# Will this change to a Trainium2 kernel pass its check?

The kernel runs 3 model parts in a row (beit, qwen317, starcoder3) on the 8 cores of one Trainium2 chip. It is written with Tile and Bass and kept as a source tree under src/, which a build step joins into one file. The check builds it, runs it in the instruction-level simulator with the race detector on, and compares the outputs with a reference. The source before the change passes.

## The change

~~~diff
--- a/src/order/qwen.py
+++ b/src/order/qwen.py
@@ -19,9 +19,7 @@
     at = q_qkv.turn(k, at, 0)
     at = b_mlp.down(k, at, 0, 2, turned0, 2, (1,))
     at = q_attn.score(k, at, 0, n)
-    n = at.n
     at = q_qkv.product(k, at, 1, 9)
-    stream.issue(k, star.loads(k, 0, (s.pn, n + 1)), 2)
     n = at.n
     at = q_attn.turn(k, at, 0, u)
     turned1 = at.n
@@ -57,8 +55,10 @@
     return at, done, at.w - 1
 def mlp(k, at, attention_done, beit_down):
     nc, s = k.nc, k.s
-    stream.issue(k, star.loads(k, 1, attention_done), 3)
-    stream.issue(k, star.loads(k, 2, (s.pw, 2 * at.w)), 3)
+    stream.issue(k, qwen.loads(k, 4, ((s.got[13], 16),)), 5)
+    stream.issue(k, star.loads(k, 0, attention_done), 5)
+    stream.issue(k, star.loads(k, 1, None), 5)
+    stream.issue(k, star.loads(k, 2, (s.pw, 2 * at.w)), 5)
     step, turned = [at], []
     def turn(m, made):
         def stage():
@@ -81,9 +81,9 @@
     w = at.w
     for h in range(2):
         q_mlp.block(k, w, w, 1, 0, h, 14)
-    stream.issue(k, star.loads(k, 3, (s.pw, 2 * w + 2)), 4)
-    stream.issue(k, star.loads(k, 4, None), 4)
-    stream.issue(k, star.loads(k, 5, (s.pw, 2 * w + 4)), 4)
+    stream.issue(k, star.loads(k, 3, (s.pw, 2 * w + 2)), 6)
+    stream.issue(k, star.loads(k, 4, (s.sent[17], 16)), 6)
+    stream.issue(k, star.loads(k, 5, None), 6)
     norm.table(k)
     n = at.n
     step[0] = s_tok.arrive_sum(k, q_tok.leave(k, at, 0, 15), 0, n)
--- a/src/order/start.py
+++ b/src/order/start.py
@@ -23,6 +23,6 @@
     stream.issue(k, qwen.loads(k, 0))
     stream.issue(k, beit.mlp_loads(k))
     stream.issue(k, qwen.loads(k, 1), 4)
-    stream.issue(k, qwen.loads(k, 2), 2)
-    stream.issue(k, qwen.loads(k, 3, ((s.cp, 12), None)), 2)
+    stream.issue(k, qwen.loads(k, 2, ((s.got[30], 16),)), 5)
+    stream.issue(k, qwen.loads(k, 3, ((s.got[9], 16), (s.sent[10], 16), (s.cp, 12))), 6)
 
--- a/src/qwen317/plan.py
+++ b/src/qwen317/plan.py
@@ -37,11 +37,12 @@
         yield "qwgate0", half(0, "gate", 0), gates[1]
     elif part == 2:
         yield "qwgate1", half(0, "gate", 1), gates[0]
+    elif part == 3:
         for h in range(2):
             yield f"qwup{h}", half(1, "up", h), gates[h]
+        yield "qdown0", by_rows(t.qdown_w, ins["qwen317_w_down"], 0), gates[2]
     else:
-        for i in range(2):
-            yield f"qdown{i}", by_rows(t.qdown_w, ins["qwen317_w_down"], i), gates[i]
+        yield "qdown1", by_rows(t.qdown_w, ins["qwen317_w_down"], 1), gates[0]
 def small(k, eng):
     ins, t, sem = k.ins, k.t, k.s.vec2
     for i, n in enumerate(("cos", "sin")):
~~~

## Review

The diff moves some weight loads to other places in the issue order, changes gates and depths, and regroups the qwen loads from part 2 on in src/qwen317/plan.py. This first look reads that file: which tiles do the groups yield, and with which gates before the change?

~~~text
$ cat -n src/qwen317/plan.py | sed -n '1,60p'
1	from src.common import arena
2	from src.common.arena import stack
3	from src.common.stream import by_features, by_rows
4	from src.common.types import BF, F32
5	VECTORS = ("qwen317_g_a", "qwen317_g_m", "starcoder3_g_m", "starcoder3_b_m")
6	STARTS = (0, 16, 32, 56, 80)
7	A = arena.ACTS
8	ROWS = [
9	    *stack(4_160, 0, 9, ("qvec", [128, 80], BF), ("qvecf", [128, 80], F32), ("qms", [128, 2, 3], F32), ("qy", [128, 32, 16], BF)),
10	    *stack(arena.QWEN_W, 0, 3, ("qqkv_w", [128, 16, 512], BF), ("qo_w", [128, 2, 2048], BF)),
11	    *stack(arena.QWEN_W + 24_576, 0, 5, ("qgu_w", [128, 2, 16, 768], BF)),
12	    *stack(arena.QWEN_W + 73_728, 1, 5, ("qdown_w", [128, 6, 2048], BF)),
13	    *stack(arena.BEIT_W, 3, 3, ("qn", [128, 3, 128], F32), ("qsw", [128, 3, 128], F32), ("qv", [128, 3, 128], F32),
14	           ("qkt", [128, 3, 256], BF), ("qp", [128, 4, 256], BF)),
15	    *stack(A, 3, 3, ("qrot", [128, 2, 384], BF), ("qval", [128, 2, 128], BF), ("qpts", [128, 2, 512], BF), ("qmix", [128, 2, 256], BF)),
16	    *stack(arena.QWEN_W + 93_184, 0, 0, ("qgs", [128, 2, 2, 128], F32)),
17	    *stack(A + 62_720, 0, 3, ("qcg", [128, 2, 3, 128], F32), ("qsg", [128, 2, 3, 128], F32), ("qcs", [128, 2, 2, 64], BF), ("qg", [128, 2, 128], BF)),
18	    *stack(A + 62_720, 5, 9, ("qrows", [33, 3072], BF)),
19	    *stack(6_144, 2, 3, ("qz", [128, 256, 8], BF)),
20	    *stack(A + 42_752, 4, 5, ("qhall", [128, 256, 16], BF)),
21	    *stack(A + 50_944, 2, 5, ("qhs", [128, 32, 16], BF), ("qzs", [128, 32, 8], BF)),
22	    *stack(A + 52_480, 2, 6, ("qx", [128, 32, 16], F32)),
23	    *stack(A + 16_384, 3, 6, ("qgot", [128, 2, 2048], BF)),
24	    *stack(A + 30_720, 3, 6, ("qpart0", [128, 2048], BF)),
25	    *stack(A + 6_144, 3, 6, ("qpart1", [128, 2048], BF)),
26	    *stack(arena.BEIT_W, 5, 5, ("qact", [128, 2, 768], F32), ("qhr", [128, 2, 768], BF), ("qhidt", [128, 2, 768], BF)),
27	]
28	def loads(k, part, gates=(None, None)):
29	    ins, t = k.ins, k.t
30	    half = lambda i, n, h: by_features(t.qgu_w[:, i, 8 * h:8 * h + 8, :], ins[f"qwen317_w_{n}"], h)
31	    if part == 0:
32	        for n, a, b in (("q", 0, 256), ("k", 256, 384), ("v", 384, 512)):
33	            w = ins[f"qwen317_w_{n}"].rearrange("(h p j) n -> h p j n", p=128, j=8)
34	            yield f"qw{n}", [(t.qqkv_w[:, 8 * h:8 * h + 8, a:b], w[h]) for h in range(2)], gates[0]
35	    elif part == 1:
36	        yield "qo_w", by_rows(t.qo_w, ins["qwen317_w_o"], 0) + by_rows(t.qo_w, ins["qwen317_w_o"], 1), gates[0]
37	        yield "qwgate0", half(0, "gate", 0), gates[1]
38	    elif part == 2:
39	        yield "qwgate1", half(0, "gate", 1), gates[0]
40	        for h in range(2):
41	            yield f"qwup{h}", half(1, "up", h), gates[h]
42	    else:
43	        for i in range(2):
44	            yield f"qdown{i}", by_rows(t.qdown_w, ins["qwen317_w_down"], i), gates[i]
45	def small(k, eng):
46	    ins, t, sem = k.ins, k.t, k.s.vec2
47	    for i, n in enumerate(("cos", "sin")):
48	        eng.dma_start(t.qcs[:, i], ins[f"qwen317_{n}"].rearrange("(m t) d -> t m d", t=128)).then_inc(sem, 16)
49	    for i, n in enumerate(("g_qn", "g_kn")):
50	        eng.dma_start(t.qg[:, i], ins[f"qwen317_{n}"][:].unsqueeze(0).to_broadcast([128, 128])).then_inc(sem, 16)
51	def vec(k, name):
52	    i = VECTORS.index(name)
53	    return k.t.qvecf[:, STARTS[i]:STARTS[i + 1]]
54	def part(k, m):
55	    return (k.t.qpart0, k.t.qpart1)[m]
~~~

The groups yield qqkv_w, qo_w, qgu_w and qdown_w pieces, each with its gate; how a gate is applied is not in those lines. Starting from stream.issue in the diff: where are stream.issue, the loads functions and the consumers that wait for a streamed piece?

~~~text
$ grep -rnE 'stream\.|def issue|def loads|def mlp_loads|qwup|qwgate|qdown|qgu_w|sloads' src
src/starcoder3/plan.py:24:def loads(k, part, gate):
src/qwen317/mlp.py:13:        landed(k, nc.tensor, *(("qwgate0", "qwgate1"), ("qwup0", "qwup1"))[i])
src/qwen317/mlp.py:15:    left, right = lambda j: t.qhall[:, m * 128:m * 128 + 128, j], lambda j: t.qgu_w[:, i, j, cols]
src/qwen317/mlp.py:40:        landed(k, nc.tensor, f"qdown{i}")
src/qwen317/mlp.py:42:                     lambda c, cols: t.qdown_w[:, c, base + cols.start:base + cols.stop], 6, part(k, m)[:, base:base + 1024], ((s.sent[sent], 16),),
src/qwen317/plan.py:11:    *stack(arena.QWEN_W + 24_576, 0, 5, ("qgu_w", [128, 2, 16, 768], BF)),
src/qwen317/plan.py:12:    *stack(arena.QWEN_W + 73_728, 1, 5, ("qdown_w", [128, 6, 2048], BF)),
src/qwen317/plan.py:28:def loads(k, part, gates=(None, None)):
src/qwen317/plan.py:30:    half = lambda i, n, h: by_features(t.qgu_w[:, i, 8 * h:8 * h + 8, :], ins[f"qwen317_w_{n}"], h)
src/qwen317/plan.py:37:        yield "qwgate0", half(0, "gate", 0), gates[1]
src/qwen317/plan.py:39:        yield "qwgate1", half(0, "gate", 1), gates[0]
src/qwen317/plan.py:41:            yield f"qwup{h}", half(1, "up", h), gates[h]
src/qwen317/plan.py:44:            yield f"qdown{i}", by_rows(t.qdown_w, ins["qwen317_w_down"], i), gates[i]
src/common/stream.py:2:def issue(k, loads, depth=LOADS):
src/order/qwen.py:24:    stream.issue(k, star.loads(k, 0, (s.pn, n + 1)), 2)
src/order/qwen.py:60:    stream.issue(k, star.loads(k, 1, attention_done), 3)
src/order/qwen.py:61:    stream.issue(k, star.loads(k, 2, (s.pw, 2 * at.w)), 3)
src/order/qwen.py:84:    stream.issue(k, star.loads(k, 3, (s.pw, 2 * w + 2)), 4)
src/order/qwen.py:85:    stream.issue(k, star.loads(k, 4, None), 4)
src/order/qwen.py:86:    stream.issue(k, star.loads(k, 5, (s.pw, 2 * w + 4)), 4)
src/order/start.py:7:    stream.issue(k, beit.loads(k, 0))
src/order/start.py:22:    stream.issue(k, beit.loads(k, 1))
src/order/start.py:23:    stream.issue(k, qwen.loads(k, 0))
src/order/start.py:24:    stream.issue(k, beit.mlp_loads(k))
src/order/start.py:25:    stream.issue(k, qwen.loads(k, 1), 4)
src/order/start.py:26:    stream.issue(k, qwen.loads(k, 2), 2)
src/order/start.py:27:    stream.issue(k, qwen.loads(k, 3, ((s.cp, 12), None)), 2)
src/beit/plan.py:32:def loads(k, part):
src/beit/plan.py:50:def mlp_loads(k):
~~~

The grep answered: issue is defined in src/common/stream.py line 2, and the callers sit in src/order/start.py lines 7 to 27 and src/order/qwen.py. This look from that line: what does the depth argument do, on which queue do loads run, and on which engine do the gates wait?

~~~text
$ cat -n src/common/stream.py | sed -n '1,50p'
1	from src.common.sems import LOADS
2	def issue(k, loads, depth=LOADS):
3	    nc, ring = k.nc, k.s.ld
4	    for name, dmas, gate in loads:
5	        if gate is not None:
6	            nc.sync.wait_ge(*gate)
7	        for dst, src in dmas:
8	            i = k.dmas
9	            if i >= depth:
10	                nc.sync.wait_ge(ring[(i - depth) % LOADS], 16 * ((i - depth) // LOADS + 1))
11	            nc.sync.dma_start(dst, src).then_inc(ring[i % LOADS], 16)
12	            k.dmas = i + 1
13	        k.load[name] = (k.dmas - min(len(dmas), LOADS), k.dmas)
14	def landed(k, eng, *names):
15	    for name in names:
16	        for i in range(*k.load[name]):
17	            eng.wait_ge(k.s.ld[i % LOADS], 16 * (i // LOADS + 1))
18	def by_features(dst, w, h):
19	    rows = w.rearrange("(h p j) n -> h j p n", p=128, j=8)
20	    return [(dst[:, j, :], rows[h, j]) for j in range(8)]
21	def by_rows(dst, w, block, to=None):
22	    part = lambda b: slice(1024 * b, 1024 * b + 1024)
23	    rows = w.rearrange("(c p) n -> c p n", p=128)
24	    return [(dst[:, c, part(block if to is None else to)], rows[c, :, part(block)]) for c in range(rows.shape[0])]
~~~

The grep placed star.loads at src/starcoder3/plan.py line 24, with calls from src/order/qwen.py lines 24 to 86. This look from that line: which tiles and addresses do starcoder3 parts 0 to 5 fill, which gate does each piece get, and which earlier tiles may share those bytes?

~~~text
$ cat -n src/starcoder3/plan.py | sed -n '1,50p'
1	from src.common import arena
2	from src.common.arena import stack
3	from src.common.stream import by_features, by_rows
4	from src.common.types import BF, F32
5	A, Q = arena.ACTS, arena.QWEN_W
6	ROWS = [
7	    *stack(14_848, 0, 9, ("srow", [1, 768], BF)),
8	    *stack(17_664, 0, 9, ("pick", [33, 32], BF)),
9	    *stack(Q, 4, 7, ("sup0_w", [128, 16, 768], BF)),
10	    *stack(arena.BEIT_W + 12_288, 5, 7, ("sup1_w", [128, 8, 768], BF)),
11	    *stack(Q + 24_576, 6, 7, *((f"sdown{i}_w", [128, 6, 1024], BF) for i in range(3))),
12	    *stack(A + 10_240, 5, 6, ("shall0", [128, 128, 24], BF)),
13	    *stack(A + 24_576, 5, 7, ("shall1", [128, 128, 24], BF)),
14	    *stack(A + 37_376, 5, 7, ("sx", [128, 32, 24], F32), ("shs", [128, 32, 24], BF)),
15	    *stack(Q + 86_016, 6, 7, ("shr", [128, 2, 768], BF)),
16	    *stack(A, 7, 7, ("spart", [128, 2, 3072], BF)),
17	    *stack(Q + 61_440, 6, 7, ("shidt", [128, 2, 768], BF)),
18	    *stack(A + 42_752, 7, 7, ("srows", [16, 6, 1024], BF)),
19	    *stack(Q + 73_728, 7, 7, ("sgot", [128, 2, 3072], BF)),
20	    *stack(arena.BEIT_W, 7, 7, *((f"sout{i}", [128, 1024 * n], BF) for i, n in enumerate((1, 2, 1, 1, 1)))),
21	]
22	PIECES = ((0, 1, 27), (1, 3, 28), (3, 4, 29), (4, 5, 32), (5, 6, 33))
23	UNDER_OUT = ("qact", "qhr", "qhidt", "qn", "qsw", "qv", "qkt", "qp", "bqkv_w", "bo_w", "bup_w", "bdown_w", "sup1_w")
24	def loads(k, part, gate):
25	    up, t = k.ins["starcoder3_w_up"], k.t
26	    if part < 2:
27	        chunks = [d for h in range(2) for d in by_features(t.sup0_w[:, 8 * h:8 * h + 8, :], up, h)]
28	        yield f"sup{part}", (chunks[:10], chunks[10:])[part], gate
29	    elif part == 2:
30	        yield "sup2", by_features(t.sup1_w, up, 2), gate
31	        yield "sbias", [(t.qrows[32:33, :], k.ins["starcoder3_b_down"][:].unsqueeze(0))], None
32	    else:
33	        i = part - 3
34	        yield f"sdown{i}", by_rows(getattr(t, f"sdown{i}_w"), k.ins["starcoder3_w_down"], i, 0), gate
35	def up_weight(k, j, cols):
36	    return k.t.sup0_w[:, j, cols] if j < 16 else k.t.sup1_w[:, j - 16, cols]
~~~

issue waits on nc.sync for a gate and then for DMA i-depth on ring slot (i-depth)%LOADS; sup0_w, sup1_w and sdown share BEIT_W and QWEN_W with earlier tiles. This look from both files: what is LOADS, and who sets or waits on cp, got, sent, pw and pn?

~~~text
$ grep -rnE 'LOADS =|LOADS,|s\.cp|\.got\b|s\.sent|QWEN_W =|BEIT_W =|ACTS =|BEIT_W,|def stack|\.pw\b|s\.pn' src
src/starcoder3/tokens.py:31:            nc.tensor.wait_ge(s.got[x_in], 16)
src/starcoder3/tokens.py:36:                nc.tensor.matmul(bank, t.sel[:], t.sgot[:, m, cols], start=False, stop=True).then_inc(s.pw, 1)
src/starcoder3/tokens.py:41:        (by_act if h else by_dve)(k, t.srows[:, 3 * m + i, half], wide(k, w)[:16, half], (s.pw, 2 * w + 1 + h), s.fw[w % 2])
src/starcoder3/mlp.py:13:        nc.tensor.wait_ge(s.got[x], 16)
src/starcoder3/mlp.py:21:    accumulate(k, bank, left, right, CHUNKS, t.srow[:, cols], first).then_inc(s.pw, 1)
src/starcoder3/mlp.py:22:    nc.scalar.wait_ge(s.pw, 2 * w + 1 + h)
src/starcoder3/plan.py:20:    *stack(arena.BEIT_W, 7, 7, *((f"sout{i}", [128, 1024 * n], BF) for i, n in enumerate((1, 2, 1, 1, 1)))),
src/qwen317/tokens.py:24:    nc.tensor.wait_ge(s.got[x], 16)
src/qwen317/tokens.py:27:    nc.vector.wait_ge(s.pn, n + 1)
src/qwen317/tokens.py:41:    nc.tensor.wait_ge(s.got[x_in], 16)
src/qwen317/tokens.py:43:    nc.vector.wait_ge(s.pn, n + 1)
src/qwen317/tables.py:8:    last.then_inc(s.cp, 1)
src/qwen317/tables.py:9:    nc.gpsimd.wait_ge(s.cp, 11)
src/qwen317/tables.py:18:    last.then_inc(s.cp, 1)
src/qwen317/mlp.py:12:        nc.tensor.wait_ge(s.got[x], 16)
src/qwen317/mlp.py:19:    accumulate(k, bank, left, right, 16, first=8 * (between is not None)).then_inc(s.pw, 1)
src/qwen317/mlp.py:21:        nc.scalar.wait_ge(s.pw, 2 * w + 1 + h)
src/qwen317/mlp.py:25:        nc.vector.wait_ge(s.pw, 2 * w + 1 + h)
src/qwen317/mlp.py:42:                     lambda c, cols: t.qdown_w[:, c, base + cols.start:base + cols.stop], 6, part(k, m)[:, base:base + 1024], ((s.sent[sent], 16),),
src/qwen317/plan.py:13:    *stack(arena.BEIT_W, 3, 3, ("qn", [128, 3, 128], F32), ("qsw", [128, 3, 128], F32), ("qv", [128, 3, 128], F32),
src/qwen317/plan.py:26:    *stack(arena.BEIT_W, 5, 5, ("qact", [128, 2, 768], F32), ("qhr", [128, 2, 768], BF), ("qhidt", [128, 2, 768], BF)),
src/qwen317/attention.py:11:    nc.tensor.wait_ge(s.cp, 6)
src/qwen317/attention.py:17:        nc.tensor.matmul(bank[:, m * 128:wd], t.ident[:], t.mask[:], start=False, stop=True).then_inc(s.pn, 1)
src/qwen317/attention.py:18:        peak(k, at.soft + e, bank[:, :wd], (s.pn, n + 1), (s.fn[n % 4], 1), p)
src/qwen317/attention.py:32:    last.then_inc(s.pn, 1)
src/qwen317/attention.py:33:    by_act(k, t.qpts[:, m, :256 * b], bank[:, :256 * b], (s.pn, n + 1), s.fn[n % 4])
src/qwen317/attention.py:43:    last.then_inc(s.pn, 1)
src/qwen317/attention.py:44:    by_act(k, t.qmix[:, m, :], narrow(k, n)[:, :256], (s.pn, n + 1), s.fn[n % 4])
src/qwen317/qkv.py:8:    nc.tensor.wait_ge(s.got[x], 16)
src/qwen317/qkv.py:11:    accumulate(k, narrow(k, n), lambda j: t.qz[:, m * 128:m * 128 + 128, j], lambda j: t.qqkv_w[:, j, :], 8).then_inc(s.pn, 1)
src/qwen317/qkv.py:12:    nc.scalar.wait_ge(s.pn, n + 1)
src/qwen317/qkv.py:31:    nc.vector.wait_ge(s.cp, 12)
src/qwen317/qkv.py:45:    by_dve(k, k.t.qkt[:, :, m * 128:m * 128 + 128], narrow16(k, n)[:, :384].rearrange("p (h q) -> p h q", h=3), (k.s.pn, n + 1), k.s.fn[n % 4])
src/schedule.py:16:        done |= {(k.s.got[24], 16): [getattr(t, n)[:] for n in star_plan.UNDER_OUT]}
src/schedule.py:17:        done |= {(k.s.got[19 + i], first.LANDED): [k.y[i][:, :]] for i in range(2)}
src/schedule.py:18:        done |= {(k.s.got[x], first.LANDED): [getattr(t, f"sout{i}")[:]] for i, (_, _, x) in enumerate(star_plan.PIECES)}
src/schedule.py:36:        nc.gpsimd.wait_ge(s.sent[x], first.SENT if x in (19, 20, 27, 28, 29, 32, 33) else 16)
src/common/first.py:19:            g.remote_dma(place(rank), source, remote_sem=s.got[x], local_sem=s.sent[x], pid=first.pnc, routing_id=arm.pa.rid, dma_engine_mask=ENGINES)
src/common/first.py:21:                g.sem_inc(s.got[x], LANDED)
src/common/norm.py:12:    nc.tensor.matmul(narrow(k, n)[:, :t], k.t.ones[:], k.t.nsum[:, o:o + t], start=True, stop=True).then_inc(s.pn, 1)
(105 lines in all)
~~~

The first grep listed mlp.py lines 13 to 42 as consumers of qwgate, qwup and qdown pieces. This look from it: in which order does the tensor engine use gate, up and down weights, and which semaphore sends and receipts bracket them?

~~~text
$ cat -n src/qwen317/mlp.py | sed -n '1,60p'
1	from src.common import project
2	from src.common.arena import wide
3	from src.common.matmul import accumulate, accumulate_begin
4	from src.common.stream import landed
5	from src.common.types import AF, OP
6	from src.qwen317.plan import part
7	def block(k, w, w_gate, m, i, h, x, between=None):
8	    nc, s, t = k.nc, k.s, k.t
9	    a, b = (0, 512, 768)[h:h + 2]
10	    bank, cols = wide(k, w)[:, a:b], slice(a, b)
11	    if h == 0:
12	        nc.tensor.wait_ge(s.got[x], 16)
13	        landed(k, nc.tensor, *(("qwgate0", "qwgate1"), ("qwup0", "qwup1"))[i])
14	        nc.tensor.wait_ge(s.fw[w % 2], 2 * (w // 2))
15	    left, right = lambda j: t.qhall[:, m * 128:m * 128 + 128, j], lambda j: t.qgu_w[:, i, j, cols]
16	    if between is not None:
17	        accumulate_begin(k, bank, left, right, 8)
18	        between()
19	    accumulate(k, bank, left, right, 16, first=8 * (between is not None)).then_inc(s.pw, 1)
20	    if i == 0:
21	        nc.scalar.wait_ge(s.pw, 2 * w + 1 + h)
22	        nc.scalar.activation(t.qact[:, m, cols], bank, AF.Silu).then_inc(s.fw[w % 2], 1)
23	    else:
24	        nc.vector.wait_ge(s.fw[w_gate % 2], 2 * (w_gate // 2) + 2)
25	        nc.vector.wait_ge(s.pw, 2 * w + 1 + h)
26	        nc.vector.tensor_tensor(t.qhr[:, m, cols], t.qact[:, m, cols], bank, op=OP.mult).then_inc(s.fw[w % 2], 1)
27	def turn(k, at, m, made, piece):
28	    project.turn(k, at.n, k.t.qhr[:, m, :], (range(4), range(4, 6))[piece], k.t.qhidt[:, m, :], (k.s.fw[made % 2], 2 * (made // 2) + 1 + piece))
29	    return at._replace(n=at.n + 1)
30	def down(k, at, m, made, turned, sent):
31	    nc, s, t = k.nc, k.s, k.t
32	    step = [at]
33	    def rest():
34	        n = step[0].n
35	        step[0] = turn(k, step[0], m, made, 1)
36	        nc.tensor.wait_ge(s.fn[n % 4], n // 4 + 1)
37	    nc.tensor.wait_ge(s.fn[turned % 4], turned // 4 + 1)
38	    for i in range(2):
39	        base = 1024 * i
40	        landed(k, nc.tensor, f"qdown{i}")
41	        project.down(k, at.w + i, lambda c: t.qhidt[:, m, c * 128:c * 128 + 128],
42	                     lambda c, cols: t.qdown_w[:, c, base + cols.start:base + cols.stop], 6, part(k, m)[:, base:base + 1024], ((s.sent[sent], 16),),
43	                     early=4 * (i == 0), between=rest)
44	    return step[0]._replace(w=at.w + 2)
~~~

The diff shows only parts of src/order/qwen.py, so the engine orders around the moved loads are unread. This look from its hunks: what stands on nc.sync and the tensor engine in attention and the first part of the mlp function?

~~~text
$ cat -n src/order/qwen.py | sed -n '1,80p'
1	from src.beit import mlp as b_mlp
2	from src.beit.config import REST
3	from src.common import exchange, norm, stream
4	from src.common.warm import warm
5	from src.qwen317 import attention as q_attn, mlp as q_mlp, plan as qwen, qkv as q_qkv, tokens as q_tok
6	from src.starcoder3 import plan as star, tokens as s_tok
7	def attention(k, at, turned0, turned4):
8	    nc, s = k.nc, k.s
9	    u = at.soft
10	    at = q_qkv.product(k, at, 0, 8)
11	    at = q_qkv.rotate(k, at, 0)
12	    at = b_mlp.down(k, at, 0, 2, turned0, 2, (0,))
13	    b_mlp.table(k)
14	    one = at.n
15	    at = b_mlp.up(k, at, 1, 4)
16	    b_mlp.activate(k, 3, one, turned4)
17	    norm.table(k)
18	    n = at.n
19	    at = q_qkv.turn(k, at, 0)
20	    at = b_mlp.down(k, at, 0, 2, turned0, 2, (1,))
21	    at = q_attn.score(k, at, 0, n)
22	    n = at.n
23	    at = q_qkv.product(k, at, 1, 9)
24	    stream.issue(k, star.loads(k, 0, (s.pn, n + 1)), 2)
25	    n = at.n
26	    at = q_attn.turn(k, at, 0, u)
27	    turned1 = at.n
28	    at = b_mlp.turn(k, at, 3, one)
29	    at = q_attn.mix(k, at, 0, n)
30	    n = at.n - 1
31	    at = q_qkv.rotate(k, at, 1)
32	    for eng in (nc.scalar, nc.vector):
33	        for x in (5, 6):
34	            eng.wait_ge(s.sent[x], 16)
35	    at = q_attn.project(k, at, 0, n, 10)
36	    at = b_mlp.down(k, at, 1, 3, turned1, 2, (0,))
37	    n = at.n
38	    at = q_qkv.turn(k, at, 1)
39	    at = b_mlp.down(k, at, 1, 3, turned1, 2, (1,))
40	    at = q_attn.score(k, at, 1, n)
41	    b_mlp.table(k)
42	    two = at.n
43	    at = b_mlp.up(k, at, 2, 31)
44	    b_mlp.activate(k, 4, two, turned0)
45	    norm.table(k)
46	    at = q_tok.enter_sum(k, at, 0, 10)
47	    n = at.n
48	    at = q_attn.turn(k, at, 1, u + 2)
49	    turned2 = at.n
50	    at = b_mlp.turn(k, at, 4, two)
51	    at = q_tok.enter_finish(k, at, 0, 13)
52	    at = q_attn.mix(k, at, 1, n)
53	    n = at.n - 1
54	    at = q_attn.project(k, at, 1, n, 11)
55	    done = (s.pw, 2 * at.w)
56	    at = b_mlp.down(k, at, 2, 4, turned2, 30)
57	    return at, done, at.w - 1
58	def mlp(k, at, attention_done, beit_down):
59	    nc, s = k.nc, k.s
60	    stream.issue(k, star.loads(k, 1, attention_done), 3)
61	    stream.issue(k, star.loads(k, 2, (s.pw, 2 * at.w)), 3)
62	    step, turned = [at], []
63	    def turn(m, made):
64	        def stage():
65	            turned.append(step[0].n)
66	            step[0] = q_mlp.turn(k, step[0], m, made, 0)
67	        return stage
68	    w = at.w
69	    for i in range(2):
70	        for h in range(2):
71	            q_mlp.block(k, w + i, w, 0, i, h, 13, turn(0, w + 1) if i and h else None)
72	            if (i, h) == (0, 0):
73	                step[0] = q_tok.enter_sum(k, step[0], 1, 11)
74	            if (i, h) == (0, 1):
75	                norm.table(k)
76	                step[0] = q_tok.enter_finish(k, step[0], 1, 14)
77	    at = q_mlp.down(k, step[0]._replace(w=w + 2), 0, w + 1, turned[0], 10)
78	    q_attn.send(k, 15, 0, (at.w - 2, at.w - 1))
79	    nc.gpsimd.wait_ge(s.got[15], 16)
80	    b_mlp.send(k, 12, REST, [beit_down])
~~~

Before DMA i, issue waits for DMA i-depth, so depth caps the outstanding DMAs; sdown1 lies over gate chunks 8 to 15 of qgu_w and sdown2 over up chunks 0 to 7. This look from the diff's third hunk: which tensor work and sends, such as sent[17], stand before sdown loads, and who still reads qgu_w?

~~~text
$ cat -n src/order/qwen.py | sed -n '78,125p'
78	    q_attn.send(k, 15, 0, (at.w - 2, at.w - 1))
79	    nc.gpsimd.wait_ge(s.got[15], 16)
80	    b_mlp.send(k, 12, REST, [beit_down])
81	    w = at.w
82	    for h in range(2):
83	        q_mlp.block(k, w, w, 1, 0, h, 14)
84	    stream.issue(k, star.loads(k, 3, (s.pw, 2 * w + 2)), 4)
85	    stream.issue(k, star.loads(k, 4, None), 4)
86	    stream.issue(k, star.loads(k, 5, (s.pw, 2 * w + 4)), 4)
87	    norm.table(k)
88	    n = at.n
89	    step[0] = s_tok.arrive_sum(k, q_tok.leave(k, at, 0, 15), 0, n)
90	    def center():
91	        step[0] = s_tok.arrive_center(k, step[0], 0)
92	    q_mlp.block(k, w + 1, w, 1, 1, 0, 14, center)
93	    step[0] = s_tok.arrive_finish(k, step[0], 0, 17)
94	    q_mlp.block(k, w + 1, w, 1, 1, 1, 14, turn(1, w + 1))
95	    at = q_mlp.down(k, step[0]._replace(w=w + 2), 1, w + 1, turned[1], 11)
96	    nc.gpsimd.wait_ge(s.sent[12], 16)
97	    q_attn.send(k, 16, 1, (at.w - 2, at.w - 1))
98	    nc.gpsimd.wait_ge(s.pw, 2 * at.w)
99	    exchange.grant(k, 1)
100	    return at
~~~

The grep did not show LOADS itself; stream.py line 1 imports it from src/common/sems.py. This look from that import: what is LOADS, and are got, sent, cp and the load ring separate semaphores or shared ones?

~~~text
$ cat -n src/common/sems.py | sed -n '1,60p'
1	from types import SimpleNamespace
2	LOADS = 10
3	EXCHANGES = 34
4	def take(tc):
5	    one = tc.alloc_semaphore
6	    many = lambda name, n: [one(f"{name}{i}") for i in range(n)]
7	    return SimpleNamespace(
8	        pw=one("pw"), pn=one("pn"),
9	        fw=many("fw", 2), fn=many("fn", 4),
10	        ld=many("ld", LOADS),
11	        vec=one("vec"), vec2=one("vec2"), own=one("own"),
12	        cp=one("cp"), cd=one("cd"),
13	        bs=one("bs"), bm=one("bm"), br=one("br"), bx=one("bx"), bw=one("bw"),
14	        sx=one("sx"), sr=one("sr"), sp=one("sp"),
15	        nd=one("nd"), na=one("na"),
16	        rd=one("rd"), ra=one("ra"),
17	        ga=one("ga"), gd=one("gd"),
18	        res=one("res"), res2=one("res2"),
19	        end=one("end"),
20	        got=many("got", EXCHANGES), sent=many("sent", EXCHANGES),
21	        credit=many("credit", 2), credit_sent=many("credit_sent", 2),
22	    )
~~~

The next open part is the exchange order behind got[30], got[9], got[13], sent[10] and sent[17]. This look from those gates in the diff: which lines send exchanges 30, 9, 10, 13 and 17, and which lines write or wait on nc.sync?

~~~text
$ grep -rnE 'send\(|nc\.sync|send_|exchange\.|gather\(|scatter\(|, (30|31|17|9|13)\)|sem_clear' src
src/starcoder3/tokens.py:24:    exchange.gather(k, x, spread((t.shall0, t.shall1)[m][:]), t.shs[:, own, :].rearrange("p (m t) c -> p m (t c)", t=16))
src/starcoder3/mlp.py:37:        exchange.scatter(k, x, t.sgot[:, m:m + 1, piece], t.spart[:, m:m + 1, piece])
src/qwen317/tokens.py:18:    exchange.gather(k, x, spread(t.qz[:])[:, m:m + 1], t.qzs[:, own, :].rearrange("p (m t) c -> p m (t c)", t=16))
src/qwen317/tokens.py:36:    exchange.gather(k, x, spread(t.qhall[:])[:, m:m + 1], t.qhs[:, own, :].rearrange("p (m t) c -> p m (t c)", t=16))
src/qwen317/attention.py:57:    send(k, x, m, (w, w + 1))
src/qwen317/attention.py:59:def send(k, x, m, ends):
src/qwen317/attention.py:62:    exchange.scatter(k, x, k.t.qgot[:, m:m + 1, :], part(k, m)[:].unsqueeze(1))
src/schedule.py:27:        with tc.If(nc.sync.partition_id() == 0):
src/schedule.py:29:                nc.sync.dma_start(outs[i][:, :], k.y[i][:, :])
src/schedule.py:32:                nc.sync.dma_start(outs[2][row:row + 128, col:col + 1024 * (b - a)], getattr(t, f"sout{i}")[:])
src/common/first.py:9:def send(k, sends):
src/common/stream.py:6:            nc.sync.wait_ge(*gate)
src/common/stream.py:10:                nc.sync.wait_ge(ring[(i - depth) % LOADS], 16 * ((i - depth) // LOADS + 1))
src/common/stream.py:11:            nc.sync.dma_start(dst, src).then_inc(ring[i % LOADS], 16)
src/common/exchange.py:1:def scatter(k, x, out, in_):
src/common/exchange.py:4:def gather(k, x, out, in_):
src/order/qwen.py:23:    at = q_qkv.product(k, at, 1, 9)
src/order/qwen.py:43:    at = b_mlp.up(k, at, 2, 31)
src/order/qwen.py:51:    at = q_tok.enter_finish(k, at, 0, 13)
src/order/qwen.py:56:    at = b_mlp.down(k, at, 2, 4, turned2, 30)
src/order/qwen.py:78:    q_attn.send(k, 15, 0, (at.w - 2, at.w - 1))
src/order/qwen.py:80:    b_mlp.send(k, 12, REST, [beit_down])
src/order/qwen.py:93:    step[0] = s_tok.arrive_finish(k, step[0], 0, 17)
src/order/qwen.py:97:    q_attn.send(k, 16, 1, (at.w - 2, at.w - 1))
src/order/qwen.py:99:    exchange.grant(k, 1)
src/order/star.py:24:    s_mlp.block(k, w, 0, 0, 17)
src/order/star.py:51:    first.send(k, [((), 19, first.rows_of(k.y[0]), t.brows[:]), ((), 20, first.rows_of(k.y[1]), t.qrows[:32, :2048]), s_tok.piece(k, 0, [gate])])
src/order/star.py:59:    first.send(k, [s_tok.piece(k, 1, [gate, gate2])])
src/order/star.py:67:    first.send(k, pieces)
src/order/front.py:13:    exchange.grant(k, 0)
src/order/front.py:20:            b_mlp.gather(k, x, tiles, step)
src/order/front.py:33:    b_attn.send(k, 30, (2,), ends[2])
src/order/front.py:61:    b_mlp.send(k, 5, (3,), (at.w - 1,))
src/order/front.py:65:    b_mlp.gather(k, 4, (0, 1), step)
src/order/front.py:69:    b_mlp.send(k, 6, (4,), (at.w - 1,))
src/order/front.py:77:    b_mlp.gather(k, 31, (2,), step)
src/beit/mlp.py:27:def gather(k, x, tiles, step):
src/beit/mlp.py:29:    exchange.gather(k, x, tiles_of(k, "bhall", tiles).rearrange("p (m r t) c -> p m r (t c)", r=8, t=16),
src/beit/mlp.py:55:def send(k, x, tiles, ends):
src/beit/mlp.py:58:    exchange.scatter(k, x, tiles_of(k, "bgot" if tiles[0] >= 3 else "blate", tiles), tiles_of(k, "bpart", tiles))
(44 lines in all)
~~~

LOADS is 10, semaphores are separate; line 93 of order/qwen.py passes 17 ahead of the last up block at line 94. Hazards: sdown2 over up chunks 0-7 still read by line 94; gates got[9], got[13], sent[10] stalling sync; ring depth 6 to 5. From line 93: what precedes send 17?

~~~text
$ cat -n src/starcoder3/tokens.py | sed -n '1,45p'
1	from src.common import exchange, first, norm
2	from src.common.arena import wide
3	from src.common.evac import by_act, by_dve
4	from src.common.types import OP
5	from src.qwen317.plan import vec
6	from src.qwen317.tokens import spread
7	from src.starcoder3.config import EPS, WIDTH
8	from src.starcoder3.plan import PIECES
9	def arrive_sum(k, at, m, n):
10	    nc, s, t = k.nc, k.s, k.t
11	    own = slice(16 * m, 16 * m + 16)
12	    nc.gpsimd.wait_ge(s.fn[n % 4], n // 4 + 1)
13	    nc.gpsimd.tensor_copy(t.sx[:, own, 16:], t.qy[:, own, :8]).then_inc(s.res, 1)
14	    nc.vector.tensor_copy(t.sx[:, own, :16], t.qy[:, own, :]).then_inc(s.nd, 1)
15	    nc.vector.wait_ge(s.res, m + 1)
16	    return norm.ln_sum(k, at._replace(dve=at.dve + 1), t.sx[:, own, :])
17	def arrive_center(k, at, m):
18	    return norm.ln_center(k, at, k.t.sx[:, 16 * m:16 * m + 16, :], WIDTH)
19	def arrive_finish(k, at, m, x):
20	    nc, s, t = k.nc, k.s, k.t
21	    own = slice(16 * m, 16 * m + 16)
22	    at = norm.ln_finish(k, at, vec(k, "starcoder3_g_m"), vec(k, "starcoder3_b_m"), WIDTH, EPS, t.shs[:, own, :])
23	    nc.gpsimd.wait_ge(s.nd, at.dve)
24	    exchange.gather(k, x, spread((t.shall0, t.shall1)[m][:]), t.shs[:, own, :].rearrange("p (m t) c -> p m (t c)", t=16))
25	    return at
26	def leave(k, at, m, i, x_in):
27	    nc, s, t, w = k.nc, k.s, k.t, at.w
28	    nc.tensor.wait_ge(s.fw[w % 2], 2 * (w // 2))
29	    for last in (False, True):
30	        if last:
31	            nc.tensor.wait_ge(s.got[x_in], 16)
32	        for h in range(2):
33	            bank = wide(k, w)[:16, 512 * h:512 * h + 512]
34	            cols = slice(1024 * i + 512 * h, 1024 * i + 512 * h + 512)
35	            if last:
36	                nc.tensor.matmul(bank, t.sel[:], t.sgot[:, m, cols], start=False, stop=True).then_inc(s.pw, 1)
37	            else:
38	                nc.tensor.matmul(bank, t.pick[:, 16 * m:16 * m + 16], t.qrows[:, cols], start=True, stop=False)
39	    for h in range(2):
40	        half = slice(512 * h, 512 * h + 512)
41	        (by_act if h else by_dve)(k, t.srows[:, 3 * m + i, half], wide(k, w)[:16, half], (s.pw, 2 * w + 1 + h), s.fw[w % 2])
42	    return at._replace(w=w + 1), (s.fw[w % 2], 2 * (w // 2) + 2)
43	def piece(k, i, gates):
44	    a, b, x = PIECES[i]
45	    return gates, x, first.tokens_of(getattr(k.t, f"sout{i}")), k.t.srows[:, a:b, :].rearrange("p i f -> p (i f)")
~~~

The send order of 17 decides whether line 94 is covered. The other side is placement, from the stack calls in both plan files: where do stack and the arena bases put tiles, and does any line there or in exchange.py add an ordering of its own?

~~~text
$ grep -rnE 'def (stack|scatter|gather|grant)|wait|ACTS|BEIT_W|QWEN_W|remote_dma|alloc|tile\(|dep|free|release|fence' src/common
src/common/first.py:18:                g.wait_ge(*gate)
src/common/first.py:19:            g.remote_dma(place(rank), source, remote_sem=s.got[x], local_sem=s.sent[x], pid=first.pnc, routing_id=arm.pa.rid, dma_engine_mask=ENGINES)
src/common/norm.py:10:    nc.tensor.wait_ge(s.fn[n % 4], n // 4)
src/common/norm.py:11:    nc.tensor.wait_ge(s.nd, step)
src/common/norm.py:16:    nc.scalar.wait_ge(s.pn, n + 1)
src/common/norm.py:18:    nc.scalar.wait_ge(s.fn[n % 4], n // 4 + 1)
src/common/norm.py:20:    nc.vector.wait_ge(s.na, at.norm + 1)
src/common/norm.py:24:    nc.vector.wait_ge(s.nd, at.dve)
src/common/norm.py:32:    nc.vector.wait_ge(s.pn, n + 1)
src/common/norm.py:34:    nc.vector.wait_ge(s.fn[n % 4], n // 4 + 1)
src/common/norm.py:36:    nc.vector.wait_ge(s.nd, q + 1)
src/common/norm.py:44:    nc.vector.wait_ge(s.nd, q)
src/common/norm.py:47:    nc.vector.wait_ge(s.nd, q + 1)
src/common/norm.py:49:    nc.vector.wait_ge(s.nd, q + 2)
src/common/norm.py:56:    nc.vector.wait_ge(s.nd, q)
src/common/norm.py:58:    nc.vector.wait_ge(s.nd, q + 1)
src/common/norm.py:70:    nc.vector.wait_ge(s.nd, q)
src/common/warm.py:4:    nc.tensor.wait_ge(s.fn[n % 4], n // 4)
src/common/arena.py:4:FIXED, BEIT_W, ACTS, QWEN_W = 0, 18_432, 43_008, 113_664
src/common/arena.py:5:def stack(offset, born, dies, *items):
src/common/arena.py:21:    return SimpleNamespace(**{name: nc.alloc_sbuf_tensor_at(name, shape, dtype, offset=base + at) for name, shape, dtype, at, *_ in rows})
src/common/gains.py:9:        nc.vector.wait_ge(s.ga, c + 1)
src/common/stream.py:2:def issue(k, loads, depth=LOADS):
src/common/stream.py:6:            nc.sync.wait_ge(*gate)
src/common/stream.py:9:            if i >= depth:
src/common/stream.py:10:                nc.sync.wait_ge(ring[(i - depth) % LOADS], 16 * ((i - depth) // LOADS + 1))
src/common/stream.py:17:            eng.wait_ge(k.s.ld[i % LOADS], 16 * (i // LOADS + 1))
src/common/project.py:5:    k.nc.tensor.wait_ge(*ready)
src/common/project.py:12:        nc.tensor.wait_ge(s.fw[w % 2], 2 * (w // 2))
src/common/project.py:21:            (nc.scalar if h else nc.vector).wait_ge(*gate)
src/common/evac.py:1:def by_act(k, out, bank, full, free):
src/common/evac.py:2:    k.nc.scalar.wait_ge(*full)
src/common/evac.py:3:    k.nc.scalar.copy(out, bank).then_inc(free, 1)
src/common/evac.py:4:def by_dve(k, out, bank, full, free):
src/common/evac.py:5:    k.nc.vector.wait_ge(*full)
src/common/evac.py:6:    k.nc.vector.tensor_copy(out, bank).then_inc(free, 1)
src/common/rows.py:5:    nc.tensor.wait_ge(*ready)
src/common/rows.py:8:        nc.tensor.wait_ge(s.fn[n % 4], n // 4)
src/common/consts.py:15:        nc.gpsimd.wait_ge(s.cp, 2 * i + 1)
src/common/consts.py:27:    nc.vector.wait_ge(s.cp, 2)
(55 lines in all)
~~~

Before send 17, gpsimd waits s.nd for norm work (tokens.py line 23); the block at line 94 of order/qwen.py comes later, and its matmuls raise pw to 2w+4. Fixed addresses carry no added guard in those lines. Still open: exact exchange order behind got[9], got[13] and sent[10], and ring reuse after depth drops from 6 to 5. Does the check report the sdown2 overlap?

## Verdict

1. The change replaces the gate (s.pw, 2w+4) of star part 5 by none; ahead of it on nc.sync stands (s.sent[17], 16).
2. Placement: sdown2_w lies at Q+24,576+2*12,288 = Q+49,152, for 12,288 bytes. qgu_w starts at Q+24,576 and each half takes 16*768*2 = 24,576, so sdown2_w covers up chunks 0 to 7 (both plan.py files). alloc_sbuf_tensor_at fixes the addresses.
3. Readers: line 94 of order/qwen.py runs the m=1 up block with h=1, reading columns 512 to 768 of all 16 chunks and raising pw to 2w+4. The old gate covered it.
4. Send 17 is issued in arrive_finish at line 93. On vector, the product of h=0 waits for pw 2w+3 (mlp.py line 25), so that half is covered. The h=1 matmuls follow line 93 on tensor, and nothing read makes send 17 wait for them. Depth 6 waits only for older loads.
5. sdown0 keeps 2w+2, which covers sdown1 over gate chunks 8 to 15. qgs at Q+93,184 stays behind cp 12 for both qdown halves. Parts 0 to 2 follow attention_done and pw 2*at.w.
6. Open: whether got[9], got[13] or sent[10] could block sync, and slot reuse after depth 6 to 5. Both weigh less: the old code also lowered depth, and the gated weights are likely used later.
7. The heaviest risk is step 4: the sdown2 write races with the h=1 reads.

Forecast: data race.

## The check

~~~text
tile_stack_beit_qwen317_starcoder3.py: 40 modules, 1470 lines
E   concourse.bass_interp.WorkerRaceCondition: Worker process crashed during simulation: 1 (exit code 1), 2 (exit code 1), 3 (exit code 1), 4 (exit code 1), 5 (exit code 1), 6 (exit code 1), 7 (exit code 1), 8 (exit code 1)
E   Worker 1 raised bass_rust.RaceCondition: Single-core race (core 0)
E   WRITE(timed_kernel/sdown2_w_185) without proper synchronization with prior op READ(timed_kernel/qgu_w_151) which is PE instruction #729, but this WRITE is only synchronized with PE instructions through #728. The current op is SDMA packets on HWDGE queue of SP (qSPDynamicHW) engines 0,1,2,3,4,5,6,7,8,9,10,11,12,13,14,15 (#114 on engine 0).
E   Prior Instruction I-2409 :  PE Matmult out=[dt.float32@psum_set+512:[[4096, 128], [1, 256]]] in=[dt.bfloat16@timed_kernel/qgu_w_151_set+12800:[[24576, 128], [1, 256]], dt.bfloat16@timed_kernel/qhall_169_set+2048:[[4096, 128], [16, 128]]] start_tensor_calc=True stop_tensor_calc=False tile_size=(128, 128) tile_position=(0, 0)  layer=timed_kernel
E   Current Instruction I-2308 :  SP DMACopy wait:S[ld8]>=176 out=[dt.bfloat16@timed_kernel/sdown2_w_185_set:[[6144, 128], [1, 1024]]] in=[dt.bfloat16@starcoder3_w_down_set+2048:[[3072, 128], [1, 1024]]] queue=qSPDynamicHW mode=Copy oob_is_err=True cce_op=AluOpType.bypass single_packet=False ant_dge_precooked=True  update:S[ld4]+=16 layer=timed_kernel
E   Prior READ AP: PhysicalAccessPattern(ap=[[24576, 128], [1, 256]], offset=12800, dtype=dt.bfloat16, dynamic_ap_info=None, memref='timed_kernel/qgu_w_151', memsetref='timed_kernel/qgu_w_151_set', shape_register=None, bass_ap=None)
E   Current WRITE AP: PhysicalAccessPattern(ap=[[6144, 128], [1, 1024]], offset=0, dtype=dt.bfloat16, dynamic_ap_info=None, memref='timed_kernel/sdown2_w_185', memsetref='timed_kernel/sdown2_w_185_set', shape_register=None, bass_ap=None)
E   Shadow view of prior READ:1109
E   Shadow view of current WRITE:1251
E   Prior Instruction Traceback:
E     File "test_sim_stack_beit_qwen317_starcoder3.py", line 1161, in test_tile_stack_beit_qwen317_starcoder3
E       _rtest()
E     File "test_sim_stack_beit_qwen317_starcoder3.py", line 867, in test_tile_stack_beit_qwen317_starcoder3
E       _ret = tile_stack_beit_qwen317_starcoder3_kernel(tc, ins, outs)
E     File "src/main.py:14, in tile_stack_beit_qwen317_starcoder3_kernel
E       schedule__run(tc, ins, outs)
E     File "src/schedule.py:24, in schedule__run
E       at = order_qwen__mlp(k, at, *before)
E     File "src/order/qwen.py:94, in order_qwen__mlp
E       qwen317_mlp__block(k, w + 1, w, 1, 1, 1, 14, turn(1, w + 1))
E     File "src/qwen317/mlp.py:17, in qwen317_mlp__block
E       common_matmul__accumulate_begin(k, bank, left, right, 8)
E     File "src/common/matmul.py:11, in common_matmul__accumulate_begin
E       k.nc.tensor.matmul(out, left(j), right(j), start=j == 0, stop=False)
E   Current Instruction Traceback:
E     File "test_sim_stack_beit_qwen317_starcoder3.py", line 1161, in test_tile_stack_beit_qwen317_starcoder3
E       _rtest()
E     File "test_sim_stack_beit_qwen317_starcoder3.py", line 867, in test_tile_stack_beit_qwen317_starcoder3
E       _ret = tile_stack_beit_qwen317_starcoder3_kernel(tc, ins, outs)
E     File "src/main.py:14, in tile_stack_beit_qwen317_starcoder3_kernel
E       schedule__run(tc, ins, outs)
E     File "src/schedule.py:24, in schedule__run
E       at = order_qwen__mlp(k, at, *before)
E     File "src/order/qwen.py:86, in order_qwen__mlp
E       common_stream__issue(k, starcoder3_plan__loads(k, 5, None), 6)
E     File "src/common/stream.py:11, in common_stream__issue
E       nc.sync.dma_start(dst, src).then_inc(ring[i % common_sems__LOADS], 16)
E   caused by RuntimeError: in instruction I-2308: OpDebugInfo(OpDebugInfoData { op_name: None, tensorizer_id: None, filename: Some("tile_stack_beit_qwen317_starcoder3.py"), lineno: Some(77), bass_funcname: Some("common_stream__issue"), kernel_name: Some("test_tile_stack_beit_qwen317_starcoder3:timed_kernel"), 
E   (The other workers' errors are in this exception's `raised`, and on stderr.)
1 failed
~~~

## Finding the cause

The check reported the sdown2_w write at line 86 of src/order/qwen.py against the qgu_w read of PE instruction #729, from line 94, so the sdown2 overlap does fire. The read offset 12800 is chunk 16 (16*768=12288) plus column 512. Open until the run: does one restored gate suffice, and do depth 6 and the moved loads hold?

The race detector names the write to sdown2_w (I-2308, issued from src/order/qwen.py line 86) and the earlier read of qgu_w by PE instruction #729, the first h=1 matmul of the m=1 up block at line 94. sdown2_w lies over up chunks 0 to 7 of qgu_w. The write is synchronized with PE through #728. The change replaced the gate (s.pw, 2w+4) of star part 5 by None, relying on (s.sent[17], 16) of part 4. Send 17 is issued in arrive_finish at line 93, before the h=1 block, so it covers the h=0 block (pw 2w+3) and not the h=1 block, whose last matmul raises pw to 2(w+1)+1+1 = 2w+4.

~~~diff
--- a/src/order/qwen.py
+++ b/src/order/qwen.py
@@ -83,7 +83,7 @@
         q_mlp.block(k, w, w, 1, 0, h, 14)
     stream.issue(k, star.loads(k, 3, (s.pw, 2 * w + 2)), 6)
     stream.issue(k, star.loads(k, 4, (s.sent[17], 16)), 6)
-    stream.issue(k, star.loads(k, 5, None), 6)
+    stream.issue(k, star.loads(k, 5, (s.pw, 2 * w + 4)), 6)
     norm.table(k)
     n = at.n
     step[0] = s_tok.arrive_sum(k, q_tok.leave(k, at, 0, 15), 0, n)
~~~

The kernel likely passes. The sdown2 DMAs then wait for pw 2w+4, after the last qgu_w matmul of line 94, while depth 6, the sent[17] gate of sdown1 and the regrouped qwen loads stay. The remaining risk is a further race or a ring semaphore fault that the first race hid.

~~~text
tile_stack_beit_qwen317_starcoder3.py: 40 modules, 1470 lines
Relative error of output 0 in the simulator: 3.404e-03
Relative error of output 1 in the simulator: 4.942e-03
Relative error of output 2 in the simulator: 5.508e-03
1 passed
~~~

## Why

In src/order/qwen.py line 86 the change gave the load of sdown2_w the gate None, in place of (s.pw, 2 * w + 4). By the plan files, sdown2_w lies over up chunks 0 to 7 of qgu_w. The h=1 matmuls at line 94 still read those chunks, while the nearest gate ahead on nc.sync, s.sent[17], belongs to a send issued at line 93. The first run reported a RaceCondition: the write was synchronized with PE instructions through #728, and the read was #729. Restoring the pw gate on that load, with the rest of the change kept, gave a pass. In these runs, the load over qgu_w's up chunks held when gated on the pw count of their last reading block, and raced when it relied on a send issued before that block.

Read before the verdict: src/qwen317/plan.py:1-60, src/common/stream.py:1-50, src/starcoder3/plan.py:1-50, src/qwen317/mlp.py:1-60, src/order/qwen.py:1-80, src/order/qwen.py:78-125, src/common/sems.py:1-60, src/starcoder3/tokens.py:1-45.
